# Will this change to a Trainium2 kernel pass its check?

The kernel runs 3 model parts in a row (electra, cnx2, lstm) on the 8 cores of one Trainium2 chip. It is written with Tile and Bass and kept as a source tree under src/, which a build step joins into one file. The check builds it, runs it in the instruction-level simulator with the race detector on, and compares the outputs with a reference. The source before the change passes.

## The change

~~~diff
--- a/src/cnx2/output.py
+++ b/src/cnx2/output.py
@@ -1,10 +1,12 @@
+from src.common.order import after
 from src.common.types import BF16, P
 from src.cnx2.config import CT, D, T
 TILES = T // P
 def rows(k, i):
-    x, y, ps = k.sb("l_xT"), k.sb(f"c_y{i % 2}"), k.ps(6 + i % 2, [P, D], BF16, "y1")
+    x, y, ps = k.sb("l_xT"), k.sb(f"c_y{i}"), k.ps(6 + i % 2, [P, D], BF16, "y1")
     for t in range(CT):
         k.nc.tensor.transpose(ps[:, t * P : (t + 1) * P], x[:, t, i * P : (i + 1) * P], k.sb("ident")[:, :])
     k.nc.scalar.copy(y[:], ps[:])
-    k.nc.sync.dma_start(out=k.outs[1][i * P : (i + 1) * P, :], in_=y[:])
+def store(k, i, gate):
+    after(k, k.nc.sync.dma_start(out=k.outs[1][i * P : (i + 1) * P, :], in_=k.sb(f"c_y{i}")[:]), gate, "between exchanges")
 
--- a/src/cnx2/plan.py
+++ b/src/cnx2/plan.py
@@ -35,7 +35,7 @@
 SPANS = [
     Span("c_mask", (P, WIDE), F32, "begin", "c0_sum"),
     Span("c_yT", (P, CT, OWN), BF16, "c1_sum", "l_recur"),
-    *[Span(f"c_y{i}", (P, D), BF16, "l_recur", "l_recur") for i in range(2)],
+    *[Span(f"c_y{i}", (P, D), BF16, "l_recur", "l_recur") for i in range(T // P)],
     *block_spans(0),
     *block_spans(1),
 ]
--- a/src/electra/attention.py
+++ b/src/electra/attention.py
@@ -49,7 +49,8 @@
         if i + 1 < NT:
             normalize(k, i + 1)
         if i:
-            spin(k, 6 + i % 2, 1)
+            if i + 1 < NT:
+                spin(k, 6 + i % 2, 1)
             mix(k, i - 1)
     windows(k)
 
--- a/src/electra/qkv.py
+++ b/src/electra/qkv.py
@@ -16,7 +16,7 @@
         c = slice(h * HALF, (h + 1) * HALF)
         pairs = [(w[:, t, :], xT[:, t, c]) for t in range(KT)] + [(row[:, : 2 * E], ones[:1, :HALF])]
         group(k, qk[:, h, :HALF], pairs)
-        spin(k, 7, 2)
+        spin(k, 7, 4)
         nc.vector.tensor_single_scalar(k.sb("e_qT")[:, c], qk[:E, h, :HALF], SCALE, ALU.mult)
         nc.scalar.activation(k.sb("e_kT")[:, c], qk[E:, h, :HALF], ACT.Copy)
 def values(k):
--- a/src/lstm/plan.py
+++ b/src/lstm/plan.py
@@ -29,10 +29,10 @@
     *[Span(f"l_wback{r}_raw", (P, GATES, HS), BF16, *RAW[2 + r // 6]) for r in range(KR)],
     *[Span(f"l_win{t}", (P, CH, GATES, CU), BF16, RAW[t // 6][1], "l_recur") for t in range(KT)],
     *[Span(f"l_wback{r}", (P, CH, GATES, CU), BF16, RAW[2 + r // 6][1], "l_recur") for r in range(KR)],
-    Span("l_bin_raw", (1, GATES, HS), BF16, "c1_down", "l_begin"),
+    Span("l_bin_raw", (1, GATES, HS), BF16, "c0_conv", "l_begin"),
     Span("l_bin", (1, CH, GATES, CU), BF16, "l_begin", "l_recur"),
-    Span("l_h0", (B, H), BF16, "c1_down", "l_begin"),
-    Span("l_c0", (P, HS), BF16, "c1_down", "l_begin"),
+    Span("l_h0", (B, H), BF16, "c0_conv", "l_begin"),
+    Span("l_c0", (P, HS), BF16, "c0_conv", "l_begin"),
     Span("l_off", (P, 1), F32, "c0_conv", "c1_up"),
     Span("l_iota", (P, CT, HS), F32, "c0_up", "c1_up"),
     Span("l_sel", (P, CT, HS), BF16, "c1_up", "l_out"),
@@ -44,8 +44,8 @@
     *[Span(f"l_t{i}", (P, 3, CU), F32, "l_begin", "l_recur") for i in range(2)],
     *[Span(f"l_hb{i}", (P, CU), BF16, "l_begin", "l_recur") for i in range(2)],
     *[Span(f"l_hs{i}", (CU, P), BF16, "l_begin", "l_recur") for i in range(2)],
-    Span("l_wo", (P, KR, HS), BF16, "c1_down", "l_out"),
-    Span("l_brow", (1, HS + H), BF16, "c1_down", "l_out"),
+    Span("l_wo", (P, KR, HS), BF16, "c0_down", "l_out"),
+    Span("l_brow", (1, HS + H), BF16, "c0_conv", "l_out"),
     *[Span(f"l_wmup{t}", (P, 3, FS), BF16, "c0_conv", "l_out") for t in range(HT // 3)],
     *[Span(f"l_wmdown{m}", (P, H), BF16, "c0_down", "l_out") for m in range(FM)],
     Span("l_pick", (ROWS, Q), BF16, "begin", "l_out"),
--- a/src/lstm/recur.py
+++ b/src/lstm/recur.py
@@ -1,18 +1,21 @@
+from src.common.warm import spin
 from src.lstm.cell import update
 from src.lstm.config import B, CH, CU, STEPS
 from src.lstm.gates import Gates
+REST = 4
 AHEAD = 6
 def first_gates(k):
     got = k.sb("l_xg")
     gates = Gates(k, 0, lambda t: got[:, 0, t, :B])
     gates.state(stop=False)
     return gates
-def run(k, now, between):
+def run(k, now, arrived, between):
     h, x = k.sb("l_h"), k.sb("l_xT")
     for step in range(STEPS):
         slot = h[:, step + 1].rearrange("p (a j) b -> p a (j b)", j=CH)
         with k.exchange.open(slot, stream="state") as port:
             now.state() if step else now.inputs(stop=True)
+            arrived(step)
             then = None
             if step + 1 < STEPS:
                 rows = slice((step + 1) * B, (step + 2) * B)
@@ -23,4 +26,5 @@
                 then.inputs()
             now = then
         between(step)
+        spin(k, 7, REST)
 
--- a/src/lstm/tail.py
+++ b/src/lstm/tail.py
@@ -11,49 +11,50 @@
     def turn(self, c):
         with norm.open_turn(self.k, c) as port:
             norm.turn(self.k, c, port)
+    def arrived(self, step):
+        if 0 < step <= c_output.TILES:
+            c_output.store(self.k, step - 1, self.k.stream.gate())
     def between(self, step):
         k = self.k
         if step < c_output.TILES:
             c_output.rows(k, step)
-        if step == 3:
+        elif step == 3:
             self.open_proj(0)
         elif step == 4:
             self.close_proj(0)
         elif step == 5:
             norm.normalize(k, 0)
+            self.open_proj(1)
         elif step == 6:
             self.turn(0)
         elif step == 7:
             mlp.up(k, 0, (0, 1))
         elif step == 8:
             mlp.up(k, 0, (2,))
-            self.open_proj(1)
+            self.close_proj(1)
         elif step == 9:
-            self.close_proj(1)
-            mlp.partial(k, 0, (0,))
+            norm.normalize(k, 1)
+            mlp.partial(k, 0)
         elif step == 10:
-            norm.normalize(k, 1)
-            mlp.partial(k, 0, (1, 2))
             with mlp.open_down(k, 0) as port:
                 mlp.scatter(k, 0, port)
+            self.turn(1)
+            self.open_proj(2)
         elif step == 11:
-            self.open_proj(2)
-            norm.turned(k, 1)
+            mlp.up(k, 1)
     def rest(self):
         k = self.k
-        with norm.open_turn(k, 1) as port:
-            norm.gather(k, 1, port)
-        output.rows(k, 0)
         self.close_proj(2)
         with norm.open_turn(k, 2) as port:
-            mlp.up(k, 1)
+            mlp.partial(k, 1)
+            spin(k, 2, 3)
             norm.normalize(k, 2)
-            mlp.partial(k, 1, (0,))
             norm.turn(k, 2, port)
-        mlp.partial(k, 1, (1, 2))
         with mlp.open_down(k, 1) as port:
             mlp.scatter(k, 1, port)
-        opened, src = output.open_send(k, range(1), "out0", behind=plan.of(k, 2, "nTa")[:1, 0, 0, :1])
+        output.rows(k, 0)
+        output.rows(k, 1)
+        opened, src = output.open_send(k, range(2), "out0", behind=plan.of(k, 2, "nTa")[:1, 0, 0, :1])
         with opened as send:
             send([src])
         with mlp.open_down(k, 2) as port:
@@ -61,13 +62,12 @@
             mlp.partial(k, 2)
             mlp.scatter(k, 2, port)
         output.store(k, 0)
-        output.rows(k, 1)
+        output.store(k, 1)
         banks = output.open_rows(k, 2)
-        opened, src = output.open_send(k, range(1, 3), "out1")
+        opened, src = output.open_send(k, range(2, 3), "out1")
         with opened as send:
-            spin(k, 2, 6)
+            spin(k, 2, 8)
             output.close_rows(k, 2, banks)
             send([src])
-        output.store(k, 1)
         output.store(k, 2)
 
--- a/src/schedule.py
+++ b/src/schedule.py
@@ -50,16 +50,16 @@
     conv.take(k)
 LOADS = {
     "begin": (
-        lambda k, g: [l_plan.load_up(k, g, i) for i in range(4)],
-        lambda k, g: [l_plan.load_offset(k, g), l_plan.load_state(k, g, range(6))],
+        lambda k, g: [l_plan.load_offset(k, g), l_plan.load_small(k, g), *(l_plan.load_up(k, g, i) for i in range(4))],
+        lambda k, g: l_plan.load_state(k, g, range(6)),
     ),
     "up": (
         lambda k, g: l_plan.load_input(k, g, range(6, 12)),
         lambda k, g: l_plan.load_state(k, g, range(6, 12)),
     ),
     "down": (
-        lambda k, g: [l_plan.load_down(k, g, m) for m in range(3)],
-        lambda k, g: [l_plan.load_small(k, g), l_plan.load_proj(k, g)],
+        lambda k, g: [l_plan.load_proj(k, g), *(l_plan.load_down(k, g, m) for m in range(3))],
+        lambda k, g: None,
     ),
 }
 def block(k, b):
@@ -119,7 +119,7 @@
     spin(k, 6, 5)
     begin.take_input(k)
     tail = Tail(k)
-    recur.run(k, gates, tail.between)
+    recur.run(k, gates, tail.arrived, tail.between)
     k.stage("l_out")
     tail.rest()
 def run(k):
~~~

## Review

In what order do stages, loads and exchanges run in src/schedule.py?

~~~text
$ cat -n src/schedule.py | sed -n '1,80p'
1	from concourse import mybir
2	from src.cnx2 import conv, down, grn, plan as c_plan, taps, total, up
3	from src.common import consts
4	from src.common.types import ACT, ALL
5	from src.common.warm import spin
6	from src.electra import attention, ffn, output as e_output, plan as e_plan, proj, qkv
7	from src.lstm import begin, output as l_output, place, plan as l_plan, recur
8	from src.lstm.tail import Tail
9	def specs():
10	    return {**e_plan.specs(ALL), **c_plan.specs(ALL), **l_plan.specs(ALL)}
11	def spans():
12	    return [*consts.SPANS, *e_plan.SPANS, *c_plan.SPANS, *l_plan.SPANS]
13	def electra(k):
14	    e_plan.load_first(k)
15	    consts.build(k)
16	    begin.pick(k)
17	    e_plan.load_rest(k)
18	    for b in range(2):
19	        c_plan.load_params(k, b)
20	    c_plan.load_mask(k)
21	    attention.prepare(k)
22	    e_plan.load_residual(k)
23	    e_output.clear(k)
24	    spin(k, 7, 7)
25	    k.stage("e_qkv")
26	    qkv.transpose_x(k)
27	    spin(k, 7, 3)
28	    qkv.project(k)
29	    k.stage("e_attn")
30	    with k.exchange.open(k.sb("e_mixT")[:]) as port:
31	        attention.attend(k)
32	        port.scatter(k.sb("e_mix")[:], "R (p a) S c -> S (R p) a c", a=4)
33	    k.nc.scalar.preload_act_table(ACT.Gelu_apprx_tanh)
34	    k.stage("e_proj")
35	    e_plan.COLS.build(k, 6)
36	    ps = proj.open_sums(k)
37	    c_plan.COLS[0].build(k, 7)
38	    spin(k, 5, 12)
39	    proj.project(k, ps)
40	    k.stage("e_ffn")
41	    gate = k.stream.gate()
42	    for b in range(2):
43	        c_plan.load_weights(k, b, gate)
44	    l_plan.load_input(k, gate, range(6))
45	    y = ffn.ffn(k)
46	    taps.build(k, 0)
47	    taps.bias(k, 0)
48	    k.stage("e_out")
49	    ffn.finish(k, y)
50	    conv.take(k)
51	LOADS = {
52	    "begin": (
53	        lambda k, g: [l_plan.load_up(k, g, i) for i in range(4)],
54	        lambda k, g: [l_plan.load_offset(k, g), l_plan.load_state(k, g, range(6))],
55	    ),
56	    "up": (
57	        lambda k, g: l_plan.load_input(k, g, range(6, 12)),
58	        lambda k, g: l_plan.load_state(k, g, range(6, 12)),
59	    ),
60	    "down": (
61	        lambda k, g: [l_plan.load_down(k, g, m) for m in range(3)],
62	        lambda k, g: [l_plan.load_small(k, g), l_plan.load_proj(k, g)],
63	    ),
64	}
65	def block(k, b):
66	    ex, loads = k.exchange.open, {name: lambda g, f=f: f[b](k, g) for name, f in LOADS.items()}
67	    with ex(k.sb(f"c{b}_hTa")[:]) as port:
68	        k.stage(f"c{b}_conv")
69	        loads["begin"](k.stream.gate())
70	        if b == 0:
71	            down.prepare(k)
72	        conv.run(k, b, port)
73	    if b == 0:
74	        c_plan.COLS[1].build(k, 6)
75	        e_output.rows(k)
76	        conv.residual(k)
77	        taps.bias(k, 1)
78	        taps.build(k, 1, range(4))
79	    name = "l_wback" if b else "l_win"
80	    place.place_six(k, name, 0, 3 if b else 4)
~~~

The change edits src/lstm/plan.py. Which spans and load functions does it define?

~~~text
$ cat -n src/lstm/plan.py | sed -n '1,80p'
1	import concourse.bass as bass
2	import numpy as np
3	from src.common.arena import Span
4	from src.common.params import Columns
5	from src.common.types import BF16, CORES, F32, P
6	from src.lstm.config import B, CH, CT, CU, FM, FS, GATES, H, HS, HT, IN, KR, KT, PARTS, POS, Q, ROWS, STEPS, T, ZW
7	COLS = Columns("l", dict(b_mup=FM, g_m=HT, b_m=HT), "c0_conv", "l_begin", "l_out")
8	RAW = (("e_ffn", "c0_conv"), ("c0_up", "c0_down"), ("c1_conv", "c1_conv"), ("c1_up", "c1_down"))
9	SETS = 2
10	def part_spans(c):
11	    l = f"l{c}_"
12	    return [
13	        Span(l + "z", (ROWS, ZW), F32, "l_recur", "l_out"),
14	        Span(l + "zr", (Q, CORES, ZW), F32, "l_recur", "l_out"),
15	        Span(l + "mv", (Q, 4), F32, "l_recur", "l_out"),
16	        Span(l + "n", (Q, H), BF16, "l_recur", "l_out"),
17	        Span(l + "nT", (P, HT, Q), BF16, "l_recur", "l_out"),
18	        Span(l + "nTa", (P, CORES, HT, Q), BF16, "l_recur", "l_out"),
19	        Span(l + "hid", (P, FM, ROWS), BF16, "l_recur", "l_out"),
20	        Span(l + "ys", (ROWS, H), BF16, "l_recur", "l_out"),
21	        Span(l + "yr", (ROWS, H), BF16, "l_recur", "l_out"),
22	    ]
23	def stream(c):
24	    return f"rows{c % SETS}"
25	def of(k, c, name):
26	    return k.sb(f"l{c % SETS}_{name}")
27	SPANS = [
28	    *[Span(f"l_win{t}_raw", (P, GATES, HS), BF16, *RAW[t // 6]) for t in range(KT)],
29	    *[Span(f"l_wback{r}_raw", (P, GATES, HS), BF16, *RAW[2 + r // 6]) for r in range(KR)],
30	    *[Span(f"l_win{t}", (P, CH, GATES, CU), BF16, RAW[t // 6][1], "l_recur") for t in range(KT)],
31	    *[Span(f"l_wback{r}", (P, CH, GATES, CU), BF16, RAW[2 + r // 6][1], "l_recur") for r in range(KR)],
32	    Span("l_bin_raw", (1, GATES, HS), BF16, "c1_down", "l_begin"),
33	    Span("l_bin", (1, CH, GATES, CU), BF16, "l_begin", "l_recur"),
34	    Span("l_h0", (B, H), BF16, "c1_down", "l_begin"),
35	    Span("l_c0", (P, HS), BF16, "c1_down", "l_begin"),
36	    Span("l_off", (P, 1), F32, "c0_conv", "c1_up"),
37	    Span("l_iota", (P, CT, HS), F32, "c0_up", "c1_up"),
38	    Span("l_sel", (P, CT, HS), BF16, "c1_up", "l_out"),
39	    Span("l_c", (P, CU), F32, "l_begin", "l_recur"),
40	    Span("l_xg", (P, CORES, CT, POS), BF16, "c1_down", "l_recur"),
41	    Span("l_xT", (P, CT, T), BF16, "l_begin", "l_out"),
42	    Span("l_h", (P, STEPS + 1, KR, B), BF16, "c1_sum", "l_out"),
43	    *[Span(f"l_s{i}", (P, GATES, CU), F32, "l_begin", "l_recur") for i in range(2)],
44	    *[Span(f"l_t{i}", (P, 3, CU), F32, "l_begin", "l_recur") for i in range(2)],
45	    *[Span(f"l_hb{i}", (P, CU), BF16, "l_begin", "l_recur") for i in range(2)],
46	    *[Span(f"l_hs{i}", (CU, P), BF16, "l_begin", "l_recur") for i in range(2)],
47	    Span("l_wo", (P, KR, HS), BF16, "c1_down", "l_out"),
48	    Span("l_brow", (1, HS + H), BF16, "c1_down", "l_out"),
49	    *[Span(f"l_wmup{t}", (P, 3, FS), BF16, "c0_conv", "l_out") for t in range(HT // 3)],
50	    *[Span(f"l_wmdown{m}", (P, H), BF16, "c0_down", "l_out") for m in range(FM)],
51	    Span("l_pick", (ROWS, Q), BF16, "begin", "l_out"),
52	    Span("l_y", (ROWS, PARTS, H), BF16, "begin", "l_out"),
53	    *COLS.spans,
54	    *[s for c in range(SETS) for s in part_spans(c)],
55	]
56	def specs(all8):
57	    return {
58	        "lstm_w_o": (None, all8),
59	        "lstm_b_o": (all8,),
60	        "lstm_w_mup": (None, all8),
61	        "lstm_b_mup": (all8,),
62	        "lstm_w_mdown": (all8, None),
63	    }
64	def load_input(k, gate, tiles):
65	    w = k.ins["lstm_w_in"][:, :].rearrange("(t p) (g n) -> p t g n", p=P, g=GATES)
66	    for t in tiles:
67	        win = k.sb(f"l_win{t}_raw")
68	        k.stream.load(win, [(win[:], w[:, t, :, bass.ds(k.pid * HS, HS)])], gate=gate)
69	def load_state(k, gate, tiles):
70	    w = k.ins["lstm_w_back"][:, :].rearrange("(p r) (g n) -> p r g n", p=P, g=GATES)
71	    for r in tiles:
72	        wback = k.sb(f"l_wback{r}_raw")
73	        k.stream.load(wback, [(wback[:], w[:, r, :, bass.ds(k.pid * HS, HS)])], gate=gate)
74	def load_small(k, gate):
75	    i, ld, mine = k.ins, k.stream.load, bass.ds(k.pid * HS, HS)
76	    b, h0, c0, row = (k.sb("l_" + x) for x in ("bin_raw", "h0", "c0", "brow"))
77	    ld(b, [(b[:], i["lstm_b_in"][:].rearrange("(o g n) -> o g n", o=1, g=GATES)[:, :, mine])], gate=gate)
78	    ld(h0, [(h0[:], i["lstm_h0"][:, :])], gate=gate)
79	    ld(c0, [(c0[B * j : B * (j + 1), :], i["lstm_c0"][:, mine]) for j in range(4)], gate=gate)
80	    vec = lambda name: i[name][:].rearrange("(o n) -> o n", o=1)
~~~

The change reorders src/lstm/tail.py. What is the order of projections, turns and exchanges before the change?

~~~text
$ cat -n src/lstm/tail.py | sed -n '1,72p'
1	from src.cnx2 import output as c_output
2	from src.common.warm import spin
3	from src.lstm import mlp, norm, output, plan, proj
4	class Tail:
5	    def __init__(self, k):
6	        self.k, self.sums = k, {}
7	    def open_proj(self, c):
8	        self.sums[c] = proj.open_part(self.k, c)
9	    def close_proj(self, c):
10	        proj.close_part(self.k, c, self.sums.pop(c))
11	    def turn(self, c):
12	        with norm.open_turn(self.k, c) as port:
13	            norm.turn(self.k, c, port)
14	    def between(self, step):
15	        k = self.k
16	        if step < c_output.TILES:
17	            c_output.rows(k, step)
18	        if step == 3:
19	            self.open_proj(0)
20	        elif step == 4:
21	            self.close_proj(0)
22	        elif step == 5:
23	            norm.normalize(k, 0)
24	        elif step == 6:
25	            self.turn(0)
26	        elif step == 7:
27	            mlp.up(k, 0, (0, 1))
28	        elif step == 8:
29	            mlp.up(k, 0, (2,))
30	            self.open_proj(1)
31	        elif step == 9:
32	            self.close_proj(1)
33	            mlp.partial(k, 0, (0,))
34	        elif step == 10:
35	            norm.normalize(k, 1)
36	            mlp.partial(k, 0, (1, 2))
37	            with mlp.open_down(k, 0) as port:
38	                mlp.scatter(k, 0, port)
39	        elif step == 11:
40	            self.open_proj(2)
41	            norm.turned(k, 1)
42	    def rest(self):
43	        k = self.k
44	        with norm.open_turn(k, 1) as port:
45	            norm.gather(k, 1, port)
46	        output.rows(k, 0)
47	        self.close_proj(2)
48	        with norm.open_turn(k, 2) as port:
49	            mlp.up(k, 1)
50	            norm.normalize(k, 2)
51	            mlp.partial(k, 1, (0,))
52	            norm.turn(k, 2, port)
53	        mlp.partial(k, 1, (1, 2))
54	        with mlp.open_down(k, 1) as port:
55	            mlp.scatter(k, 1, port)
56	        opened, src = output.open_send(k, range(1), "out0", behind=plan.of(k, 2, "nTa")[:1, 0, 0, :1])
57	        with opened as send:
58	            send([src])
59	        with mlp.open_down(k, 2) as port:
60	            mlp.up(k, 2)
61	            mlp.partial(k, 2)
62	            mlp.scatter(k, 2, port)
63	        output.store(k, 0)
64	        output.rows(k, 1)
65	        banks = output.open_rows(k, 2)
66	        opened, src = output.open_send(k, range(1, 3), "out1")
67	        with opened as send:
68	            spin(k, 2, 6)
69	            output.close_rows(k, 2, banks)
70	            send([src])
71	        output.store(k, 1)
72	        output.store(k, 2)
~~~

The first files show that parts 0 and 2 share tiles through SETS = 2. The tail calls mlp.up, partial, scatter and open_down. Which banks, tiles and streams does src/lstm/mlp.py use for them?

~~~text
$ cat -n src/lstm/mlp.py | sed -n '1,24p'
1	from src.common.matmul import copy, group
2	from src.common.types import ACT, F32, P
3	from src.lstm.config import FM, H, HT, Q, ROWS
4	from src.lstm.plan import COLS, of, stream
5	def up(k, c, tiles=range(FM)):
6	    n, hid = of(k, c, "nTa"), of(k, c, "hid")
7	    for m in tiles:
8	        ps = k.ps(6 + m % 2, [P, ROWS], F32, "mup")
9	        group(k, ps[:], [(k.sb(f"l_wmup{t // 3}")[:, t % 3, m * P : (m + 1) * P], n[:, :, t, :]) for t in range(HT)])
10	        k.nc.scalar.activation(hid[:, m, :], ps[:], ACT.Relu, bias=COLS.col(k, "b_mup", m))
11	def partial(k, c, parts=range(H // 512)):
12	    hid, ys = of(k, c, "hid"), of(k, c, "ys")
13	    for n in parts:
14	        cols = slice(n * 512, (n + 1) * 512)
15	        ps = k.ps((7, 4, 5)[n], [P, 512], F32, "mdown")
16	        group(k, ps[:], [(hid[:, m, :], k.sb(f"l_wmdown{m}")[:, cols]) for m in range(FM)])
17	        copy(k, ys[:, cols], ps[:], act=n % 2)
18	def scatter(k, c, port):
19	    port.scatter(of(k, c, "ys")[:], "R (S q) n -> S (R q) n", q=Q)
20	def down(k, c, port):
21	    partial(k, c)
22	    scatter(k, c, port)
23	def open_down(k, c):
24	    return k.exchange.open(of(k, c, "yr")[:], stream=stream(c))
~~~

The change sends output parts 0 and 1 together through open_send. How does src/lstm/output.py choose banks, slots and sources, and does it take a range of two with one source?

~~~text
$ cat -n src/lstm/output.py | sed -n '1,30p'
1	from src.common.clear import clear as clear_slots
2	from src.common.matmul import copy, group
3	from src.common.types import BF16, F32, P
4	from src.lstm.config import HS, NN, NW, Q, ROWS, ZP
5	from src.lstm.plan import of
6	def open_rows(k, c):
7	    zr, banks = of(k, c, "zr"), []
8	    for n in range(NN):
9	        ps = k.ps((4, 5, 6, 7)[n], [P, NW], F32, "last")
10	        bias = k.sb("l_brow")[:, HS + n * NW : HS + (n + 1) * NW]
11	        group(k, ps[:Q, :], [(k.sb("ones")[:1, :Q], bias)], stop=False)
12	        z = zr[:, 2 * n : 2 * n + 2, :ZP].bitcast(BF16)
13	        group(k, ps[:Q, :].rearrange("p (r n) -> p r n", n=HS), [(k.sb("ident")[:Q, :Q], z)], start=False, stop=False)
14	        banks.append(ps)
15	    return banks
16	def close_rows(k, c, banks):
17	    y, out = of(k, c, "yr"), k.sb("l_y")
18	    for n, ps in enumerate(banks):
19	        cols = slice(n * NW, (n + 1) * NW)
20	        group(k, ps[:Q, :], [(k.sb("l_pick")[:], y[:, cols])], start=False)
21	        copy(k, out[:Q, c, cols], ps[:Q, :], act=n % 2)
22	def rows(k, c):
23	    close_rows(k, c, open_rows(k, c))
24	def clear(k):
25	    clear_slots(k, k.sb("l_y")[:])
26	def open_send(k, parts, stream, behind=None):
27	    y = k.sb("l_y")[:, parts.start : parts.stop, :]
28	    return k.exchange.open_rank0([(y, lambda r: y[r * Q : (r + 1) * Q])], stream, behind), y[:Q]
29	def store(k, c):
30	    k.nc.sync.dma_start(out=k.outs[2][c * ROWS : (c + 1) * ROWS, :], in_=k.sb("l_y")[:, c, :])
~~~

The change opens projections at steps 3, 5 and 10 across recurrence steps. Which banks does src/lstm/proj.py hold between open_part and close_part?

~~~text
$ cat -n src/lstm/proj.py | sed -n '1,33p'
1	from src.common.types import BF16, F32, P
2	from src.lstm.config import B, CT, HS, KR, PART, Q, ZP
3	from src.lstm.plan import of, stream
4	class Sums:
5	    def __init__(self, k, c):
6	        self.k, self.c = k, c
7	        self.ps = k.ps(3, [P, HS], F32, "z")
8	    def term(self, lhsT, rhs, start=False, stop=False):
9	        for t in range(PART):
10	            out = self.ps[B * t : B * (t + 1), :]
11	            self.k.nc.tensor.matmul(out, lhsT(self.c * PART + t), rhs, start=start, stop=stop, tile_position=(0, B * t))
12	    def inputs(self):
13	        k, x = self.k, self.k.sb("l_xT")
14	        self.term(lambda t: k.sb("ones")[:1, :B], k.sb("l_brow")[:, :HS], start=True)
15	        for i in range(CT):
16	            self.term(lambda t: x[:, i, t * B : (t + 1) * B], k.sb("l_sel")[:, i, :])
17	    def states(self):
18	        h, w = self.k.sb("l_h"), self.k.sb("l_wo")
19	        for r in range(KR):
20	            self.term(lambda t: h[:, t + 1, r, :], w[:, r, :], stop=r == KR - 1)
21	def send(k, c, ps):
22	    z = of(k, c, "z")
23	    k.nc.vector.bn_stats(z[:, ZP:], ps[:])
24	    k.nc.scalar.copy(z[:, :ZP].bitcast(BF16), ps[:])
25	    with k.exchange.open(of(k, c, "zr")[:], stream=stream(c)) as port:
26	        port.scatter(z[:], "R (S q) n -> S q R n", q=Q)
27	def open_part(k, c):
28	    sums = Sums(k, c)
29	    sums.inputs()
30	    return sums
31	def close_part(k, c, sums):
32	    sums.states()
33	    send(k, c, sums.ps)
~~~

The store in the change uses after() and a stream gate. What does src/common/stream.py say line by line?

~~~text
$ grep -rnE . src/common/stream.py
1:from src.common.order import after
2:from src.common.types import F32
3:RING = 16
4:class Stream:
5:    def __init__(self, k):
6:        self.k, self.count = k, 0
7:        self.ring = [k.tc.alloc_semaphore(f"stream_{i}") for i in range(RING)]
8:    def gate(self, behind=None):
9:        if behind is None:
10:            return self.k.nc.tensor.nop()
11:        ps = self.k.ps(7, [1, 1], F32, "probe")
12:        return self.k.nc.tensor.matmul(ps[:, :], behind, behind, start=True, stop=True)
13:    def load(self, tile, pairs, queue="sp", gate=None):
14:        sem = self.ring[self.count % RING]
15:        self.count += 1
16:        engine = {"sp": self.k.nc.sync, "act": self.k.nc.scalar}[queue]
17:        with self.k.tc.tile_critical(name="load", done={(sem, 16 * len(pairs)): [tile[:]]}) as section:
18:            for out, in_ in pairs:
19:                engine.dma_start(out=out, in_=in_).then_inc(sem, 16)
20:        if gate:
21:            after(self.k, section, gate, "loads run between exchanges")
~~~

The size of T decides the tile counts. Which values does src/lstm/config.py give?

~~~text
$ cat -n src/lstm/config.py | sed -n '1,27p'
1	from src.common.types import CORES, P
2	STEPS = 12
3	B = 32
4	T = STEPS * B
5	H = 1536
6	IN = 768
7	KT = 2 * IN // P
8	CT = IN // P
9	HS = H // CORES
10	KR = H // P
11	HT = H // P
12	GATES = 4
13	CH = 4
14	CU = HS // CH
15	FF = 3072
16	FS = FF // CORES
17	FM = FS // P
18	EPS = 1e-5
19	POS = 48
20	PART = 4
21	PARTS = STEPS // PART
22	ROWS = PART * B
23	Q = ROWS // CORES
24	ZP = HS // 2
25	ZW = ZP + 6
26	NW = 2 * HS
27	NN = H // NW
~~~

Where do the loads "up" and "down" run in the rest of src/schedule.py?

~~~text
$ cat -n src/schedule.py | sed -n '80,130p'
80	    place.place_six(k, name, 0, 3 if b else 4)
81	    spin(k, 7, 11)
82	    with ex(k.sb(f"c{b}_sums")[:]) as port:
83	        k.stage(f"c{b}_up")
84	        up.run(k, b, port, loads["up"])
85	    if b:
86	        begin.select(k)
87	        e_output.store(k)
88	    else:
89	        begin.count(k)
90	    spin(k, 7, 5)
91	    with ex(k.sb(f"c{b}_yr")[:]) as port:
92	        k.stage(f"c{b}_down")
93	        grn.scale(k, b)
94	        down.run(k, b, port, loads["down"])
95	    if b == 0:
96	        taps.build(k, 1, range(4, 6))
97	    place.place_six(k, name, 6, 3 if b else 4)
98	    place.double(k, [f"{name}{t}" for t in range(12)])
99	    spin(k, 7, 13)
100	def cnx2(k):
101	    block(k, 0)
102	    k.stage("c0_sum")
103	    e_output.send(k, k.sb("c0_yr")[:1, 0, :1])
104	    total.first(k)
105	    block(k, 1)
106	    with k.exchange.open(k.sb("l_xg")[:]) as port:
107	        k.stage("c1_sum")
108	        total.last(k)
109	        port.gather(k.sb("c_yT")[:], "R p t c -> S p R t c")
110	def lstm(k):
111	    k.stage("l_begin")
112	    place.place(k, "l_bin", act=False)
113	    place.double(k, ["l_bin"])
114	    l_output.clear(k)
115	    begin.first_state(k)
116	    l_plan.COLS.build(k, 7)
117	    k.stage("l_recur")
118	    gates = recur.first_gates(k)
119	    spin(k, 6, 5)
120	    begin.take_input(k)
121	    tail = Tail(k)
122	    recur.run(k, gates, tail.between)
123	    k.stage("l_out")
124	    tail.rest()
125	def run(k):
126	    e = mybir.EngineType
127	    with k.tc.manual_schedule(engines={e.PE, e.Activation, e.DVE, e.Pool, e.SP}):
128	        electra(k)
129	        cnx2(k)
130	        lstm(k)
~~~

T // P is 384 / 128 = 3, so step 3 keeps its branch. src/lstm/output.py line 7 and src/lstm/proj.py line 25 share the zr tile of a set, and the change moves rows(0) past close_proj(2), a first hazard; another is the ring semaphores. Which loads are in lines 80 to 94 of src/lstm/plan.py?

~~~text
$ cat -n src/lstm/plan.py | sed -n '78,94p'
78	    ld(h0, [(h0[:], i["lstm_h0"][:, :])], gate=gate)
79	    ld(c0, [(c0[B * j : B * (j + 1), :], i["lstm_c0"][:, mine]) for j in range(4)], gate=gate)
80	    vec = lambda name: i[name][:].rearrange("(o n) -> o n", o=1)
81	    ld(row, [(row[:, :HS], vec("lstm_b_o")), (row[:, HS:], vec("lstm_b_mdown"))], gate=gate)
82	    COLS.load(k, {c: i[f"lstm_{c}"][:].rearrange("(t p) -> t p", p=P) for c in COLS.sizes}, gate=gate)
83	def load_offset(k, gate):
84	    table, off = k.nc.inline_tensor(np.array([[HS * (r % 4)] for r in range(CORES)], np.float32), "l_offs"), k.sb("l_off")
85	    k.stream.load(off, [(off[:], table[bass.ds(k.pid, 1), :].partition_broadcast(P))], gate=gate)
86	def load_proj(k, gate):
87	    wo = k.sb("l_wo")
88	    k.stream.load(wo, [(wo[:], k.ins["lstm_w_o"][:, :].rearrange("(p r) n -> p r n", p=P))], gate=gate)
89	def load_up(k, gate, i):
90	    up = k.sb(f"l_wmup{i}")
91	    k.stream.load(up, [(up[:], k.ins["lstm_w_mup"][:, :].rearrange("(i t p) n -> i p t n", p=P, t=3)[i])], gate=gate)
92	def load_down(k, gate, m):
93	    down = k.sb(f"l_wmdown{m}")
94	    k.stream.load(down, [(down[:], k.ins["lstm_w_mdown"][m * P : (m + 1) * P, :])], gate=gate)
~~~

src/common/stream.py line 17 declares a ring semaphore and a count as done for a tile, and line 14 reuses it after 16 loads. Ten loads now open block 0, then six and four follow (terms: 1 + 5 + 4, 6, 1 + 3), so l_wo is the sixteenth load after l_off and takes its semaphore. Where do the docs state what done= requires of a semaphore used again?

~~~text
$ grep -rnE 'done=|done \{|`done`' docs
(library or docs, not printed)
~~~

The docs hit at line 147 of docs/trainium-docs/programming-models/02-tile.md is followed by lists of what Tile and the kernel each do. Which duties do lines 138 to 165 leave to the kernel when two sections share a semaphore?

~~~text
$ cat -n docs/trainium-docs/programming-models/02-tile.md | sed -n '138,165p'
(library or docs, not printed)
~~~

Line 157 of 02-tile.md answers the question for the loads, whose increments come from a core's own DMAs on a semaphore listed in done=: such an increment waits until the count of the previous section is complete, so the new load order likely opens no semaphore race. What decides the result is the order of rows(0) and close_proj(2) in the new rest(). Does the check find other values in the first 128 rows of the LSTM output?

## Verdict

1. The change moves loads, stores of c_y, steps of the tail and the sends of the output.
2. Moved loads: each new birth stage precedes or equals its load (c0_conv, c0_down). Ring semaphores: 02-tile.md line 157 orders an increment behind the previous count. SBUF space was not summed, so running out of memory stays open but is likely not reached.
3. c_y: three tiles for T // P = 3 rows; store(step - 1) reads its own tile and Tile orders it after the copy. Step 3 keeps its branch.
4. Banks: Sums use 3, and each Sums closes before the next opens (3 to 4, 5 to 8, 10 to rest).
5. Heaviest risk: plan.of uses c % 2, so parts 0 and 2 share l0_zr. output.open_rows (lines 12 and 13) adds zr of its part as the residual. Before, output.rows(0) stood ahead of close_proj(2), whose proj.send scatters part 2 into l0_zr.
6. Now close_proj(2) comes first and output.rows(0) runs after open_down(1). rows(0) is traced behind the exchange into l0_zr, so it reads part 2's z. It is written memory of the same tile, so a race or bad read is not likely. l0_yr still holds part 0, as open_down(2) comes later. Output part 0 becomes z of part 2 plus the MLP of part 0: wrong values.

Forecast: wrong values.

## The check

~~~text
tile_stack_electra_cnx2_lstm.py: 46 modules, 1435 lines
Relative error of output 0 in the simulator: 4.383e-03
Relative error of output 1 in the simulator: 5.747e-03
Relative error of output 2 in the simulator: 6.429e-01
E   AssertionError: relative error 6.429079e-01 > 2e-2 in output 2
E   assert 0.6429079405090768 < 0.02
1 failed
~~~

## Finding the cause

The check stopped at output 2 with relative error 6.429e-01 against 2e-2, while outputs 0 and 1 stay under 6e-3. Output 2 is the LSTM output, which agrees with the reading of the overwritten l0_zr. Does reading it for part 0 before part 2 is sent bring output 2 under the limit?

src/lstm/output.py lines 12 and 13 add zr of the part as the residual, and plan.of maps parts 0 and 2 to the same l0_zr, since SETS is 2. The change moved output.rows(k, 0) in Tail.rest from before self.close_proj(2) to after the scatter of open_down(k, 1). close_proj(2) calls proj.send, which scatters the projection of part 2 into l0_zr. Then rows(0) adds part 2's projection to part 0's MLP result in l0_yr. The check reported no race, and the rows of part 0 hold wrong values.

~~~diff
--- a/src/lstm/tail.py
+++ b/src/lstm/tail.py
@@ -44,6 +44,7 @@
             mlp.up(k, 1)
     def rest(self):
         k = self.k
+        output.rows(k, 0)
         self.close_proj(2)
         with norm.open_turn(k, 2) as port:
             mlp.partial(k, 1)
@@ -52,7 +53,6 @@
             norm.turn(k, 2, port)
         with mlp.open_down(k, 1) as port:
             mlp.scatter(k, 1, port)
-        output.rows(k, 0)
         output.rows(k, 1)
         opened, src = output.open_send(k, range(2), "out0", behind=plan.of(k, 2, "nTa")[:1, 0, 0, :1])
         with opened as send:
~~~

The check likely passes: rows(0) reads part 0's projection before close_proj(2) overwrites l0_zr, and output 2 likely falls to an error near that of the other outputs, well under 2e-2. The joint send of parts 0 and 1 stays.

~~~text
tile_stack_electra_cnx2_lstm.py: 46 modules, 1435 lines
Relative error of output 0 in the simulator: 4.383e-03
Relative error of output 1 in the simulator: 5.747e-03
Relative error of output 2 in the simulator: 6.816e-03
1 passed
~~~

The fix was run again with one part left out at a time (lines of the changed kernel):
- src/lstm/tail.py:47: needed; without it: E   AssertionError: relative error 5.753789e-01 > 2e-2 in output 2
- src/lstm/tail.py:55: needed; without it: E   AssertionError: relative error 6.429079e-01 > 2e-2 in output 2

## Why

In src/lstm/plan.py, SETS is 2 and of() takes c % SETS, so parts 0 and 2 share the tile l0_zr. output.open_rows adds it as the residual, and proj.send, reached from close_proj(2), scatters part 2 into it. The change traced output.rows(k, 0) after close_proj(2), and the check reported relative error 6.429e-01 in output 2 against a limit of 2e-2. With rows(0) moved ahead of close_proj(2), the error was 6.816e-03 and the check passed. With the later rows(0) left standing as well, it was 6.429e-01 again.

In these runs, output 2 held where rows(0) read l0_zr only before close_proj(2) sent part 2 into that tile, and failed where rows(0) stood after it, alone or as a second call.

Read before the verdict: src/schedule.py:1-80, src/lstm/plan.py:1-80, src/lstm/tail.py:1-72, src/lstm/mlp.py:1-24, src/lstm/output.py:1-30, src/lstm/proj.py:1-33, src/lstm/config.py:1-27, src/schedule.py:80-130, src/lstm/plan.py:78-94, docs/trainium-docs/programming-models/02-tile.md:138-165.
